# Will this change to a Trainium2 kernel pass its check?

The kernel runs 4 model parts in a row (lintf, samvit, mingru, tinystar) on the 8 cores of one Trainium2 chip. It is written with Tile and Bass and kept as a source tree under src/, which a build step joins into one file. The check builds it, runs it in the instruction-level simulator with the race detector on, and compares the outputs with a reference. The source before the change passes.

## The change

~~~diff
--- a/src/common/stream.py
+++ b/src/common/stream.py
@@ -1,5 +1,7 @@
+from src.common.isa import F32
 from src.common.lanes import Mark
 RING = 24
+IN_FLIGHT = 1_100_000
 class Batch:
     def __init__(self, name, loads, queue="sync"):
         self.name, self.loads, self.queue = name, loads, queue
@@ -10,7 +12,7 @@
         self.order, self.issued = [], 0
         self.begin()
     def begin(self):
-        self.count, self.live, self.done = [0] * RING, {}, []
+        self.count, self.live, self.done, self.flying = [0] * RING, {}, [], []
     def add(self, batches):
         self.order += batches
     def add_first(self, batches):
@@ -32,15 +34,27 @@
         if self.count[slot]:
             engine.wait_ge(self.ring[slot], self.count[slot])
         for dst, src in batch.loads:
+            self.count[slot] += 16
+            if batch.queue == "sync":
+                self.make_room(size_of(dst), Mark(self.ring[slot], self.count[slot]))
             engine.dma_start(out=dst, in_=src).then_inc(self.ring[slot], 16)
-        self.count[slot] += 16 * len(batch.loads)
         mark = self.live[batch.name] = Mark(self.ring[slot], self.count[slot])
         self.done += [(mark, dst) for dst, _ in batch.loads]
         return mark
+    def make_room(self, size, mark):
+        while self.flying and sum(n for n, _ in self.flying) + size > IN_FLIGHT:
+            _, oldest = self.flying.pop(0)
+            self.nc.sync.wait_ge(oldest.sem, oldest.count)
+        self.flying.append((size, mark))
     def mark(self, *names):
         return [self.live.get(n) for n in names]
     def finish(self, done):
         for mark, ap in self.done:
             t = ap.tensor
             done.setdefault((mark.sem, mark.count), []).append(t[tuple(slice(None) for _ in t.shape)])
+def size_of(ap):
+    n = 4 if ap.dtype == F32 else 2
+    for k in ap.shape:
+        n *= k
+    return n
 
--- a/src/common/vectors.py
+++ b/src/common/vectors.py
@@ -9,6 +9,8 @@
     if joined:
         return [src[0:512, :].rearrange("(p k) n -> p k n", k=4), src[512:768, :].rearrange("(p k) n -> p k n", k=2)]
     return src.rearrange("(p k) n -> p k n", p=128)
+def pieces(tile, src, first, last, step):
+    return [(tile[:, k : k + step, :], src[:, k : k + step, :]) for k in range(first, last, step)]
 def wide_loads(vectors, stack):
     return [(stack[i : i + 1, : v.shape[0]], v.rearrange("(a n) -> a n", a=1)) for i, v in enumerate(vectors)]
 def tall_loads(vectors, stack):
--- a/src/lintf/loads.py
+++ b/src/lintf/loads.py
@@ -1,5 +1,5 @@
 from src.common.stream import Batch
-from src.common.vectors import tall_loads, tiled, wide_loads
+from src.common.vectors import pieces, tall_loads, tiled, wide_loads
 from src.lintf import config as C
 def batches(p):
     i, t = (lambda n: p.ins["lintf_" + n]), p.t
@@ -18,6 +18,6 @@
     ups = [Batch(f"l.up{k}", [(t("l.up")[:, k, :], up[:, k, :])]) for k in range(4)]
     vec = wide_loads([i(n) for n in C.WIDE_M], t("l.wide_m")) + tall_loads([i("b_mup")], t("l.tall"))
     out += [ups[0], Batch("l.vec", vec), Batch("l.rows2", rows[3:]), *ups[1:]]
-    out += [Batch(f"l.down{c}", [(t("l.down")[:, 8 * c : 8 * c + 8, :], down[:, 8 * c : 8 * c + 8, :])]) for c in range(2)]
+    out += [Batch(f"l.down{c}", pieces(t("l.down"), down, 8 * c, 8 * c + 8, 4)) for c in range(2)]
     return out
 
--- a/src/mingru/loads.py
+++ b/src/mingru/loads.py
@@ -1,9 +1,10 @@
 from src.common.stream import Batch
-from src.common.vectors import tall_loads, tiled
+from src.common.vectors import pieces, tall_loads, tiled
 from src.mingru import config as C
 def batches(p):
     i, t = (lambda n: p.ins["mingru_" + n]), p.t
-    plain = lambda name, src: Batch("m." + name, [(t("m." + name), i(src).rearrange("(k p) n -> p k n", p=128))])
+    plain = lambda name, src: Batch("m." + name, pieces(t("m." + name), i(src).rearrange("(k p) n -> p k n", p=128), 0, i(src).shape[0] // 128, 4))
+    split = lambda name, src: Batch("m." + name, pieces(t("m." + name), tiled(i(src)), 0, 4, 1))
     w = lambda name, src: Batch("m." + name, [(t("m." + name), tiled(i(src)))])
     row = lambda n: i(n).rearrange("(a n) -> a n", a=1)
     small = Batch("m.vec", tall_loads([i("b_u"), i("b_f")], t("m.vec")) + [
@@ -12,5 +13,5 @@
         (t("m.gm"), row("g_m").to_broadcast([C.ROWS, C.WIDTH])),
     ])
     own = [small, w("wf", "w_f"), w("wu", "w_u"), w("wy", "w_y"), plain("wo", "w_o")]
-    return own, [w("gate", "w_mgate"), w("up", "w_mup"), plain("down", "w_mdown")]
+    return own, [split("gate", "w_mgate"), split("up", "w_mup"), plain("down", "w_mdown")]
 
--- a/src/samvit/loads.py
+++ b/src/samvit/loads.py
@@ -1,6 +1,6 @@
 from concourse import bass
 from src.common.stream import Batch
-from src.common.vectors import tall_loads, tiled, wide_loads
+from src.common.vectors import pieces, tall_loads, tiled, wide_loads
 from src.samvit import config as C
 def batches(p, core):
     i, t = (lambda n: p.ins["samvit_" + n]), p.t
@@ -18,9 +18,9 @@
         w("wv", "w_v"),
         Batch("s.own", [(t("s.own"), pick(half))]),
         Batch("s.far", [(t("s.far"), pick(1 - half))]),
-        *[Batch(f"s.up{c}", [(t("s.up")[:, 2 * c : 2 * c + 2, :], up[:, 2 * c : 2 * c + 2, :])]) for c in range(3)],
+        *[Batch(f"s.up{c}", pieces(t("s.up"), up, 2 * c, 2 * c + 2, 1)) for c in range(3)],
     ]
     return first, [
-        *[Batch(f"s.down{c}", [(t("s.down")[:, 6 * c : 6 * c + 6, :], down[:, 6 * c : 6 * c + 6, :])]) for c in range(2)],
+        *[Batch(f"s.down{c}", pieces(t("s.down"), down, 6 * c, 6 * c + 6, 2)) for c in range(2)],
     ]
 
~~~

## Review

The diff makes the sync queue wait on older loads once more than 1,100,000 bytes are in flight, and it splits batches into pieces that share one ring semaphore. This look reads src/common/stream.py, where the ring is allocated and begin and add are defined: which engine issues loads, and what does the slot wait cover?

~~~text
$ cat -n src/common/stream.py | sed -n '1,60p'
1	from src.common.lanes import Mark
2	RING = 24
3	class Batch:
4	    def __init__(self, name, loads, queue="sync"):
5	        self.name, self.loads, self.queue = name, loads, queue
6	class Stream:
7	    def __init__(self, program):
8	        self.nc = program.nc
9	        self.ring = [program.tc.alloc_semaphore(f"load{i}") for i in range(RING)]
10	        self.order, self.issued = [], 0
11	        self.begin()
12	    def begin(self):
13	        self.count, self.live, self.done = [0] * RING, {}, []
14	    def add(self, batches):
15	        self.order += batches
16	    def add_first(self, batches):
17	        self.order[:0] = batches
18	    def through(self, name, after=None):
19	        self.hold(after)
20	        while True:
21	            batch = self.order.pop(0)
22	            self.issue(batch)
23	            if batch.name == name:
24	                return
25	    def hold(self, mark):
26	        if mark is not None:
27	            self.nc.sync.wait_ge(mark.sem, mark.count)
28	    def issue(self, batch):
29	        slot = self.issued % RING
30	        self.issued += 1
31	        engine = getattr(self.nc, batch.queue)
32	        if self.count[slot]:
33	            engine.wait_ge(self.ring[slot], self.count[slot])
34	        for dst, src in batch.loads:
35	            engine.dma_start(out=dst, in_=src).then_inc(self.ring[slot], 16)
36	        self.count[slot] += 16 * len(batch.loads)
37	        mark = self.live[batch.name] = Mark(self.ring[slot], self.count[slot])
38	        self.done += [(mark, dst) for dst, _ in batch.loads]
39	        return mark
40	    def mark(self, *names):
41	        return [self.live.get(n) for n in names]
42	    def finish(self, done):
43	        for mark, ap in self.done:
44	            t = ap.tensor
45	            done.setdefault((mark.sem, mark.count), []).append(t[tuple(slice(None) for _ in t.shape)])
~~~

Issue takes the engine from batch.queue; its slot wait covers the whole count of the slot's earlier batch, whereas make_room waits on one load's own count, partial where siblings follow it. Hazard one is a partial count that sibling loads can reach; hazard two is a wait that blocks sync. From Batch, Stream and the begin, through and hold methods: where are batches built and issued, and on which queues?

~~~text
$ grep -rnE 'Batch\(|Stream\(|\.through\(|\.issue\(|\.begin\(|\.hold\(|\.add\(\[?|add_first\(|queue=|stream\.' src
src/tinystar/query.py:11:    columns(p, t("t.cols"), parts, 3, p.stream.mark("t.vec"), p.act)
src/tinystar/query.py:14:    pool.after(p.stream.mark("t.vec")).tensor_copy(t("t.sel"), t("t.pick"))
src/tinystar/query.py:39:    p.stream.through("t.down", after=hT)
src/tinystar/query.py:81:    p.bank[bank].free = p.dve.after(m, p.stream.mark("t.vn")).tensor_copy(dst, src)
src/tinystar/mlp.py:12:    m = turned_product(p, p.bank[1], t("t.wo"), [(k, t("t.mT")[:, k, :]) for k in range(6)], B, 6, [mT, p.stream.mark("t.wo")], onto=True)
src/tinystar/mlp.py:28:    hid = up_gelu(p, t("t.hid"), x, t("t.up"), t("t.cols"), C.BIAS_UP, (0, 1, 2), h2s.there, [p.stream.mark("t.up")] * 3, per_bank=1)
src/tinystar/mlp.py:31:        steps = [(t("t.sel"), t("t.x1")[:, C.COLS[c]]), bias_row(p, t("t.eighth"), C.ROW_DOWN, C.COLS[c], C.TOTAL)] + [(t("t.hid")[:, j, :], t("t.down")[:, j, C.COLS[c]], hid[j], p.stream.mark("t.down")) for j in range(3)]
src/tinystar/loads.py:25:    plain = lambda name, src: Batch("t." + name, [(t("t." + name), i(src).rearrange("(k p) n -> p k n", p=128))])
src/tinystar/loads.py:29:        Batch("t.vec", wide_loads([i(n) for n in C.WIDE], t("t.wide")) + tall_loads([i(n) for n in C.TALL], t("t.tall")) + [
src/tinystar/loads.py:37:        Batch("t.kn", cache(p, core, "k", t("t.kn"))),
src/tinystar/loads.py:38:        Batch("t.vn", cache(p, core, "v", t("t.vn"))),
src/tinystar/loads.py:40:    first = [Batch("t.wq", split(t("t.wq"), "w_q")), Batch("t.wk", split(t("t.wk")[:, :, 0, :], "w_k")), Batch("t.wv", split(t("t.wv"), "w_v"))]
src/tinystar/loads.py:41:    return *own, first, [plain("wo", "w_o"), Batch("t.up", [(t("t.up"), tiled(i("w_up")))]), plain("down", "w_down")]
src/tinystar/attend.py:41:            lane = p.pe.after(m, p.stream.mark("t.vn"), v if j == 5 else None, p.bank[MIX].free)
src/samvit/mlp.py:23:        x1 = chain(p, out, [(other[:, k, :], t("s.far")[:, k, C.COLS[c]]) for k in range(3)], [heads.there, p.stream.mark("s.far")], part="next")
src/samvit/mlp.py:46:    p.stream.through("t.kn", after=h2[0])
src/samvit/mlp.py:47:    hid = up_gelu(p, t("s.hid"), t("s.h2T"), t("s.up"), t("s.cols"), C.BIAS_UP, (0, 1, 6, 7), h2, [p.stream.mark("s.up0", "s.up1", "s.up2")] * 3)
src/samvit/mlp.py:50:        steps += [(t("s.hid")[:, j, :], t("s.down")[:, j, C.COLS[c]], hid[j], p.stream.mark(f"s.down{j // 6}")) for j in range(12)]
src/samvit/loads.py:7:    w = lambda name, src: Batch("s." + name, list(zip((t("s." + name)[:, 0:4, :], t("s." + name)[:, 4:6, :]), tiled(i(src), joined=True))))
src/samvit/loads.py:13:        Batch("s.vec", wide_loads([i(n) for n in C.WIDE], t("s.wide")) + tall_loads([i(n) for n in C.TALL], t("s.tall"))),
src/samvit/loads.py:14:        Batch("s.rows", wide_loads([i(n) for n in C.ROWS], t("s.rows"))),
src/samvit/loads.py:15:        Batch("s.hank", [(t("s.hank"), bass.AP(i("pos_bias").tensor, 384, [[1, 128], [1023, 6], [1, 128]]))]),
src/samvit/loads.py:19:        Batch("s.own", [(t("s.own"), pick(half))]),
src/samvit/loads.py:20:        Batch("s.far", [(t("s.far"), pick(1 - half))]),
src/samvit/loads.py:21:        *[Batch(f"s.up{c}", [(t("s.up")[:, 2 * c : 2 * c + 2, :], up[:, 2 * c : 2 * c + 2, :])]) for c in range(3)],
src/samvit/loads.py:24:        *[Batch(f"s.down{c}", [(t("s.down")[:, 6 * c : 6 * c + 6, :], down[:, 6 * c : 6 * c + 6, :])]) for c in range(2)],
src/samvit/attend.py:13:    columns(p, p.t("s.cols"), parts, 1, p.stream.mark("s.vec"), p.act)
src/samvit/attend.py:50:    p.stream.through("s.up2", after=hT[0])
src/schedule.py:32:    p.stream.add_first(first[:2] + m_own[:1] + [vec])
src/schedule.py:34:        p.stream.add(batches)
src/schedule.py:39:    p.dve.after(p.stream.mark("t.vec")).tensor_scalar(p.t("t.eighth"), p.t("t.rows")[0:2, :], 0.125, None, ALU.mult)
src/schedule.py:44:        p.stream.add(l_loads.batches(p))
src/schedule.py:48:            p.stream.through("l.up0")
src/schedule.py:51:            p.stream.through("t.vec")
src/schedule.py:56:            p.stream.through("l.down1", after=states.here)
src/schedule.py:60:            p.stream.through("s.far", after=rows.here)
src/schedule.py:67:            p.stream.through("s.down1", after=heads.here)
src/schedule.py:71:            p.stream.through("m.gate", after=halves.here)
src/schedule.py:76:            p.stream.through("m.up", after=pieces.here)
src/schedule.py:81:            p.stream.through("m.down", after=trail.here)
(88 lines in all)
~~~

The grep showed where batches are built and src/schedule.py driving add and through, with holds ahead of many groups; no line with a queue argument appeared among the lines printed, though output was cut at 40 of 88. Following add_first and through into src/schedule.py: in what order do the batches issue, and is begin or clearing placed between them?

~~~text
$ cat -n src/schedule.py | sed -n '18,95p'
18	from src.samvit import plan as s_plan
19	from src.samvit import scores as s_scores
20	from src.tinystar import attend as t_attend
21	from src.tinystar import keys as t_keys
22	from src.tinystar import loads as t_loads
23	from src.tinystar import mlp as t_mlp
24	from src.tinystar import plan as t_plan
25	from src.tinystar import query as t_query
26	from src.tinystar import total as t_total
27	PLAN = [*consts.PLAN, *slots.PLAN, *l_plan.PLAN, *s_plan.PLAN, *m_plan.PLAN, *t_plan.PLAN]
28	def fill(p, core):
29	    first, second = s_loads.batches(p, core)
30	    m_own, m_late = m_loads.batches(p)
31	    vec, kn, vn, t_first, t_late = t_loads.batches(p, core)
32	    p.stream.add_first(first[:2] + m_own[:1] + [vec])
33	    for batches in (first[2:], second, m_own[1:], [kn], m_late, t_first, [vn], t_late):
34	        p.stream.add(batches)
35	def ahead(p):
36	    s_attend.ahead(p)
37	    m_scan.ahead(p)
38	    t_query.ahead(p)
39	    p.dve.after(p.stream.mark("t.vec")).tensor_scalar(p.t("t.eighth"), p.t("t.rows")[0:2, :], 0.125, None, ALU.mult)
40	def run(tc, ins, outs):
41	    with ExitStack() as stack, tc.manual_schedule():
42	        p = Program(tc, ins, outs, PLAN, stack)
43	        t, nc = p.t, p.nc
44	        p.stream.add(l_loads.batches(p))
45	        side = nc.vector.snap(nc.vector.partition_id() // 4)
46	        p.gathered = slots.gathered(p)
47	        with p.section("lintf"):
48	            p.stream.through("l.up0")
49	            core = nc.sync.partition_id()
50	            fill(p, core)
51	            p.stream.through("t.vec")
52	            consts.make(p)
53	            nc.gpsimd.remote_dma_hostgen_rebase()
54	            k, mine = l_attend.stage(p)
55	            states = exchange.gather(p, "states", t("l.states"), t("l.mine").rearrange("p j f -> p (j f)"), mine)
56	            p.stream.through("l.down1", after=states.here)
57	            y = l_mlp.stage(p, l_mix.stage(p, k, states, ahead))
58	            warm.spin(p, 0, 10)
59	            rows = exchange.swap(p, "rows", t("l.pair")[:, 0, :], t("l.pair")[:, 1, :], y)
60	            p.stream.through("s.far", after=rows.here)
61	        with p.section("samvit"):
62	            s_attend.prepare(p)
63	            qk, v = s_attend.stage(p, side)
64	            m_windows.prepare(p)
65	            mT = s_scores.stage(p, qk, v)
66	            heads = exchange.swap(p, "heads", t("s.other"), t("s.mT").rearrange("p j r -> p (j r)"), mT)
67	            p.stream.through("s.down1", after=heads.here)
68	            s_mlp.early(p, mT)
69	            part = s_mlp.stage(p, heads)
70	            halves = exchange.scatter(p, "halves", t("s.halves"), t("s.part"), part, "R (m S j) c -> S (R m j) c", m=4, j=4)
71	            p.stream.through("m.gate", after=halves.here)
72	        with p.section("mingru"):
73	            p.act.engine.preload_act_table(FN.Silu)
74	            piece, y1 = m_windows.stage(p, None)
75	            pieces = exchange.gather(p, "pieces", t("m.pieces"), t("m.piece").rearrange("p k r -> p (k r)"), piece)
76	            p.stream.through("m.up", after=pieces.here)
77	            t_keys.turn(p, range(0, 12), (4, 5, 6, 7), t_keys.double(p))
78	            warm.spin(p, 1, 7)
79	            g = m_scan.stage(p, pieces)
80	            trail = exchange.scatter(p, "trail", t("m.gT"), t("m.g"), g)
81	            p.stream.through("m.down", after=trail.here)
82	            m_mlp.early(p)
83	            warm.spin(p, 1, 12)
84	            m_mlp.stage(p, trail)
85	            exchange.to_first(p, "outs", [(p.gathered["y0"], t("l.pair")[:, 1, :]), (p.gathered["y1"], t("m.y1"))], y1)
86	        with p.section("tinystar"):
87	            t_query.prepare(p)
88	            p.stream.through("t.vn")
89	            q, k, v = t_query.stage(p)
90	            exchange.gather(p, "y2", p.gathered["y2"], t("m.y2"), None)
91	            mT = t_attend.stage(p, q, k, v)
92	            h2 = t_mlp.project(p, mT)
93	            h2s = exchange.gather(p, "h2s", t("t.h2s"), t("t.h2T").rearrange("p k r -> p (k r)"), h2)
94	            warm.spin(p, 6, 12)
95	            p.stream.hold(h2s.here)
~~~

The batch list and the samvit hunk also lie in src/samvit/loads.py, where line 7 zips two loads per weight and lines 13 and 14 build multi-load batches. This look reads the whole file: how many loads does each batch hold, in what order, and which views serve as destinations whose sizes enter make_room?

~~~text
$ cat -n src/samvit/loads.py | sed -n '1,30p'
1	from concourse import bass
2	from src.common.stream import Batch
3	from src.common.vectors import tall_loads, tiled, wide_loads
4	from src.samvit import config as C
5	def batches(p, core):
6	    i, t = (lambda n: p.ins["samvit_" + n]), p.t
7	    w = lambda name, src: Batch("s." + name, list(zip((t("s." + name)[:, 0:4, :], t("s." + name)[:, 4:6, :]), tiled(i(src), joined=True))))
8	    half = core // 4
9	    halves = i("w_o").rearrange("(a k p) n -> a p k n", a=2, p=128)
10	    pick = lambda a: halves[bass.ds(a, 1), :, :, :].rearrange("a p k n -> (a p) k n")
11	    up, down = tiled(i("w_up")), i("w_down").rearrange("(k p) n -> p k n", p=128)
12	    first = [
13	        Batch("s.vec", wide_loads([i(n) for n in C.WIDE], t("s.wide")) + tall_loads([i(n) for n in C.TALL], t("s.tall"))),
14	        Batch("s.rows", wide_loads([i(n) for n in C.ROWS], t("s.rows"))),
15	        Batch("s.hank", [(t("s.hank"), bass.AP(i("pos_bias").tensor, 384, [[1, 128], [1023, 6], [1, 128]]))]),
16	        w("wq", "w_q"),
17	        w("wk", "w_k"),
18	        w("wv", "w_v"),
19	        Batch("s.own", [(t("s.own"), pick(half))]),
20	        Batch("s.far", [(t("s.far"), pick(1 - half))]),
21	        *[Batch(f"s.up{c}", [(t("s.up")[:, 2 * c : 2 * c + 2, :], up[:, 2 * c : 2 * c + 2, :])]) for c in range(3)],
22	    ]
23	    return first, [
24	        *[Batch(f"s.down{c}", [(t("s.down")[:, 6 * c : 6 * c + 6, :], down[:, 6 * c : 6 * c + 6, :])]) for c in range(2)],
25	    ]
~~~

Schedule lines 48 to 81 give through calls; those with after= hold sync on a mark, those at lines 48 and 51 do not; no begin shows there, though p.section opens phases. In samvit, s.vec, s.rows and each w batch put several loads on one ring semaphore. From Stream.begin, finish and Program: where are begin, finish and semaphore clears called, and does section reset them?

~~~text
$ grep -rnE 'stream\.(begin|finish|issue)|def section|Stream\(|sem_clear|clear_semaphore|\.clear\(|reset|nc\.sync|queue' src
src/schedule.py:49:            core = nc.sync.partition_id()
src/common/outputs.py:2:    p.nc.sync.dma_start(out=out.rearrange("(r p) f -> p r f", p=128), in_=gathered)
src/common/outputs.py:7:        p.nc.sync.dma_start(out=rows[first : first + count, j, :, :], in_=mine[at : at + count, j, :, :])
src/common/stream.py:4:    def __init__(self, name, loads, queue="sync"):
src/common/stream.py:5:        self.name, self.loads, self.queue = name, loads, queue
src/common/stream.py:27:            self.nc.sync.wait_ge(mark.sem, mark.count)
src/common/stream.py:31:        engine = getattr(self.nc, batch.queue)
src/common/program.py:20:        self.stream = Stream(self)
src/common/program.py:25:    def section(self, name):
src/common/program.py:33:            self.stream.begin()
src/common/program.py:36:            self.stream.finish(done)
~~~

The samvit batches and their views are now known, and schedule line 44 puts the lintf batches first, so their loads begin the in-flight list. This look reads src/lintf/loads.py, changed by the diff: how many loads and which views does each batch there hold before l.up0 and through l.down1, in issue order?

~~~text
$ cat -n src/lintf/loads.py | sed -n '1,30p'
1	from src.common.stream import Batch
2	from src.common.vectors import tall_loads, tiled, wide_loads
3	from src.lintf import config as C
4	def batches(p):
5	    i, t = (lambda n: p.ins["lintf_" + n]), p.t
6	    w = lambda name, src: Batch("l." + name, [(t("l." + name), tiled(i(src)))])
7	    rows = wide_loads([i(n) for n in C.ROWS], t("l.rows"))
8	    out = [
9	        Batch("l.x", [(t("l.x"), i("x"))]),
10	        Batch("l.wide_a", wide_loads([i(n) for n in C.WIDE_A], t("l.wide_a")), "scalar"),
11	        Batch("l.rows", rows[:3], "scalar"),
12	        w("wk", "w_k"),
13	        w("wv", "w_v"),
14	        w("wq", "w_q"),
15	        w("wo", "w_o"),
16	    ]
17	    up, down = tiled(i("w_mup")), i("w_mdown").rearrange("(k p) n -> p k n", p=128)
18	    ups = [Batch(f"l.up{k}", [(t("l.up")[:, k, :], up[:, k, :])]) for k in range(4)]
19	    vec = wide_loads([i(n) for n in C.WIDE_M], t("l.wide_m")) + tall_loads([i("b_mup")], t("l.tall"))
20	    out += [ups[0], Batch("l.vec", vec), Batch("l.rows2", rows[3:]), *ups[1:]]
21	    out += [Batch(f"l.down{c}", [(t("l.down")[:, 8 * c : 8 * c + 8, :], down[:, 8 * c : 8 * c + 8, :])]) for c in range(2)]
22	    return out
~~~

The lengths behind size_of come from tile shapes in the PLAN lists that schedule line 27 joins, and the loads name tiles with the prefixes l., s., m. and t. Sizes decide when the oldest load's mark is popped. This look greps src/lintf: what shapes and types do the load destinations have?

~~~text
$ grep -rnE '"l\.(up|down|rows|tall|wide|wide_m|w[a-z]*|x[a-z]*|vec|c[a-z]*|own|pair|q[a-z]*|k[a-z]*)"|^[A-Z_, ]+ = ' src/lintf
src/lintf/mix.py:8:ALL = slice(0, 512)
src/lintf/mix.py:9:RESIDUAL = 7
src/lintf/mix.py:14:        steps = cols_by(t("l.hT"), t("l.wq"), s) + [bias_col(p, t("l.rows"), C.ROW_Q, s, 128)]
src/lintf/mix.py:15:        m = chain(p, bank.ap[:, s], steps, p.stream.mark("l.wq"))
src/lintf/mix.py:19:    parts = [(t("l.wide_m"), FOUR), (t("l.tall"), [slice(0, 128)])]
src/lintf/mix.py:20:    columns(p, t("l.cols")[:, 8:32], parts, 0, p.stream.mark("l.vec"), p.act)
src/lintf/mix.py:21:    bias = bias_row(p, t("l.rows"), C.ROW_O, ALL, 128)
src/lintf/mix.py:22:    return chain(p, p.bank[RESIDUAL].ap, [(t("ident"), t("l.x")), bias], [p.bank[RESIDUAL].free, p.stream.mark("l.rows2")], part="first")
src/lintf/mix.py:56:    return chain(p, p.bank[RESIDUAL].ap, rows_by(p.t("l.mT"), p.t("l.wo"), ALL), [mT, p.stream.mark("l.wo")], part="next")
src/lintf/config.py:1:EPS = 1e-5
src/lintf/config.py:2:FLOOR = 1e-6
src/lintf/config.py:3:GAIN, BIAS = range(2)
src/lintf/config.py:4:NORM_A, NORM_M, BIAS_UP = 0, 8, 16
src/lintf/config.py:5:ROW_K, ROW_V, ROW_Q, ROW_O, ROW_DOWN = range(5)
src/lintf/config.py:6:WIDE_A, WIDE_M = ("g_a", "b_a"), ("g_m", "b_m")
src/lintf/config.py:7:ROWS = ("b_k", "b_v", "b_q", "b_o", "b_mdown")
src/lintf/mlp.py:11:    t, cols, bank = p.t, p.t("l.cols"), p.bank[RESIDUAL]
src/lintf/mlp.py:13:    xn = centred(p, t("l.xn"), bank.ap, t("mean"), t("root")[:, 0:1], root)
src/lintf/mlp.py:15:    low, high = turn(p, t("l.xn"), (4, 5), (FOUR[0:2], FOUR[2:4]), xn)
src/lintf/mlp.py:31:    hid = up_gelu(p, t("l.hid"), t("l.h2T"), t("l.up"), t("l.cols"), C.BIAS_UP, (0, 1, 2, 3), h2, [p.stream.mark("l.up0", "l.up1", "l.up2", "l.up3")] * 4)
src/lintf/mlp.py:32:    steps = [(t("l.hid")[:, j, :], t("l.down")[:, j, :], hid[j], p.stream.mark(f"l.down{j // 8}")) for j in range(16)]
src/lintf/mlp.py:33:    m = chain(p, bank.ap, [bias_row(p, t("l.rows"), C.ROW_DOWN, ALL, 128)] + steps, bank.free, part="next")
src/lintf/mlp.py:34:    return p.dve.after(m).tensor_copy(t("l.pair")[:, 1, :], bank.ap)
src/lintf/plan.py:3:A, M = "l_attend", "l_mlp"
src/lintf/plan.py:4:PLAN = [
src/lintf/plan.py:7:        ("l.tall", (16, 128), BF16),
src/lintf/plan.py:8:        ("l.cols", (128, 32), F32),
src/lintf/plan.py:9:        ("l.rows", (5, 512), BF16),
src/lintf/plan.py:11:    *pack("recv", 16640, (A, M), [("l.wide_m", (2, 512), BF16)]),
src/lintf/plan.py:13:        ("l.wk", (128, 4, 512), BF16),
src/lintf/plan.py:14:        ("l.wv", (128, 4, 512), BF16),
src/lintf/plan.py:15:        ("l.wq", (128, 4, 512), BF16),
src/lintf/plan.py:16:        ("l.wo", (128, 4, 512), BF16),
src/lintf/plan.py:17:        ("l.up", (128, 4, 2048), BF16),
src/lintf/plan.py:18:        ("l.down", (128, 16, 512), BF16),
src/lintf/plan.py:21:        ("l.x", (128, 512), BF16),
src/lintf/plan.py:22:        ("l.xn", (128, 512), BF16),
src/lintf/plan.py:26:        ("l.k", (128, 512), BF16),
src/lintf/loads.py:7:    rows = wide_loads([i(n) for n in C.ROWS], t("l.rows"))
src/lintf/loads.py:9:        Batch("l.x", [(t("l.x"), i("x"))]),
(56 lines in all)
~~~

The grep put the begin and finish calls at src/common/program.py lines 33 and 36; its match list showed no clear in src. The lintf loads give l.up1 and l.up3 the size 128 x 2048 x 2 = 524288 bytes, against a limit of 1100000. In program.py, is begin run per section or once, and are ring semaphores reset with it?

~~~text
$ cat -n src/common/program.py | sed -n '1,60p'
1	from contextlib import contextmanager
2	from src.common.arena import Arena
3	from src.common.lanes import EPOCH, Lane
4	from src.common.stream import Stream
5	class Bank:
6	    def __init__(self, ap):
7	        self.ap, self.free = ap, None
8	class Program:
9	    def __init__(self, tc, ins, outs, plan, stack):
10	        self.tc, self.nc = tc, tc.nc
11	        nc = tc.nc
12	        self.ins = {k: v[tuple(slice(None) for _ in v.shape)] for k, v in ins.items()}
13	        self.outs = [v[:, :] for v in outs]
14	        engines = dict(pe=nc.tensor, act=nc.scalar, dve=nc.vector, pool=nc.gpsimd)
15	        self.lanes = {k: Lane(k, e, tc.alloc_semaphore("lane_" + k)) for k, e in engines.items()}
16	        self.pe, self.act, self.dve, self.pool = (self.lanes[k] for k in engines)
17	        self.arena = Arena(tc, plan, stack)
18	        self.pairs = self.arena.pairs
19	        self.bank = [Bank(self.pairs[i // 2][:, i % 2, :]) for i in range(8)]
20	        self.stream = Stream(self)
21	        self.entered = False
22	    def t(self, name):
23	        return self.arena.ap(name)
24	    @contextmanager
25	    def section(self, name):
26	        done = {}
27	        EPOCH[0] += 1
28	        with self.tc.tile_critical(name=name, done=done):
29	            for lane in self.lanes.values():
30	                lane.begin()
31	            for bank in self.bank:
32	                bank.free = None
33	            self.stream.begin()
34	            self.finished, self.foreign = {}, []
35	            yield
36	            self.stream.finish(done)
37	            for sem, count, ap in self.foreign:
38	                done.setdefault((sem, count), []).append(whole(ap))
39	            for lane in self.lanes.values():
40	                assert lane.covered, f"{name}: the last instructions of {lane.name} raise nothing"
41	                if lane.count:
42	                    late = [whole(a) for n, a in lane.touched.items() if n not in self.finished]
43	                    done.setdefault((lane.sem, lane.count), []).extend(late)
44	            for tensor, mark in self.finished.values():
45	                done.setdefault((mark.sem, mark.count), []).append(tensor)
46	    def finish(self, ap, mark):
47	        self.finished[ap.tensor.name] = (whole(ap), mark)
48	def whole(ap):
49	    t = ap.tensor
50	    return t[tuple(slice(None) for _ in t.shape)]
~~~

Schedule line 32 and lintf lines 20 and 21 order s.vec, s.rows, m.vec and t.vec after l.up0 and before l.vec and l.up1, so small loads from multi-load batches stand ahead of l.up1 in the in-flight list. Their marks, but for the last of each batch, are partial counts. In the docs, what do the pages say on semaphore races and DMA completion order?

~~~text
$ grep -rnE '[Ss]emaphore race|race detector|out of order|different increments|completion order|in any order|partial|same queue' docs
(library or docs, not printed)
~~~

This look turns to the checker itself, because whether the partial count fires rests on how it treats several DMA increments on one semaphore. The diff makes make_room wait with wait_ge on such counts. In lib/concourse, where is a semaphore race defined or reported, and which lines describe DMA queues' ordering?

~~~text
$ grep -rnE '[Ss]emaphore race|[Ss]em(aphore)?_?[Rr]ace|ambiguous|race.*semaphore|semaphore.*race' lib/concourse
(library or docs, not printed)
~~~

Section calls begin once per section (program.py line 33), and flying restarts there as count does. The docs grep pointed to docs/trainium-docs/engines/05-dma-engines.md lines 97 and 425 to 427, the lib grep to lib/concourse/race_detector.pyi line 42, SemaphoreRace. Read the stub: does it define how several DMA increments against one waited count are judged?

~~~text
$ cat -n lib/concourse/race_detector.pyi | sed -n '1,80p'
(library or docs, not printed)
~~~

The stub names SemaphoreRace without stating its rule, so that stayed unshown. By lintf lines 19 to 21 l.vec has three loads on one slot, and up3 forces l.up1 out of the FIFO, hence l.vec's first mark, 16, after its siblings were issued. Following docs/trainium-docs/engines/05-dma-engines.md line 97: do DMAs of one queue complete in issue order?

~~~text
$ cat -n docs/trainium-docs/engines/05-dma-engines.md | sed -n '97,150p'
(library or docs, not printed)
~~~

The last lines say that a DMA is split over up to 16 engines finishing independently, each engine used adding 1, and that for HWDGE the issuing sequencer writes the unused engines' share at once, so completion is not atomic per load. A count of 16 on a semaphore with sibling loads pending can thus mix increments. The detector's own rule, which the stub did not state, remains open. Does the check report a semaphore race?

## Verdict

1. The change makes sync wait on the oldest in-flight load above 1,100,000 bytes, with a mark per load, and splits batches into pieces. Before, marks and slot waits used a batch's full count (stream.py 32-37).
2. Deadlock: in the diff the new waits name loads already issued on sync, so they likely cannot block for ever; closed on those lines.
3. Section reset: program.py 33 calls begin once per section, resetting flying and count together; whether the hardware count is cleared with it was not read, but the old code had the same dependence. Open, weighed low.
4. Partial counts: l.vec (lintf/loads.py 19-20) holds three loads, two from WIDE_M and one tall, on one ring semaphore, with marks 16, 32 and 48. Line 20 issues l.rows2 and l.up1 to l.up3 after it. Each up is 128 x 2048 x 2 = 524288 bytes; three make 1572864, above the limit. So by l.up3 the FIFO pops l.up1 and, before it, l.vec's first load: a wait for 16 while all three loads have been issued. s.vec, issued earlier, is likely hit first in the same way.
5. Increments of the siblings can meet that wait: the DMA page, lines 147-150, has a DMA's engines finish independently and, for HWDGE with fewer than 16 engines used, the rest of the 16 written at once. Nothing orders the siblings' increments after the wait. The detector's rule was not printed, but SemaphoreRace exists (race_detector.pyi 42). This weighs most: semaphore race.

Forecast: semaphore race.

## The check

~~~text
tile_stack_lintf_samvit_mingru_tinystar.py: 46 modules, 1575 lines
E   concourse.bass_interp.WorkerRaceCondition: Worker process crashed during simulation: 1 (exit code 1), 2 (exit code 1), 3 (exit code 1), 4 (exit code 1), 5 (exit code 1), 6 (exit code 1), 7 (exit code 1), 8 (exit code 1)
E   Worker 1 raised bass_rust.SemaphoreRace: SP (I-317) waits for semaphore $113 load8 >= 16, which can be met by SP (I-162) (incremented it to 16) and also by SP (I-168) (incremented it to 112): on hardware the wait may pass after either.
E   (The other workers' errors are in this exception's `raised`, and on stderr.)
1 failed
~~~

## Finding the cause

The check answered that it does report SemaphoreRace: SP waits for load8 >= 16, which both the first s.vec load and the load raising it to 112 can meet. The cure waits for the highest issued count of a slot. From mark.sem in make_room: how are Mark objects defined, and do other batches name a queue besides sync?

~~~text
$ grep -rnE 'Mark =|class Mark|namedtuple|"scalar"|"gpsimd"|"vector"|"sync"' src
src/common/stream.py:6:    def __init__(self, name, loads, queue="sync"):
src/common/stream.py:38:            if batch.queue == "sync":
src/common/lanes.py:2:class Mark:
src/lintf/loads.py:10:        Batch("l.wide_a", wide_loads([i(n) for n in C.WIDE_A], t("l.wide_a")), "scalar"),
src/lintf/loads.py:11:        Batch("l.rows", rows[:3], "scalar"),
~~~

This look follows the pieces helper in the diff, whose plain form divides i(src).shape[0] by 128 in steps of 4 and whose split form covers 0 to 4. From the mingru batches m.wo, m.down, m.gate and m.up: what shapes do these tiles have, so that every row is loaded and none beyond the tile?

~~~text
$ grep -rnE '"m\.(wo|down|gate|up|wf|wu|wy|vec|gm)"' src/mingru/plan.py
6:        ("m.vec", (2, 128), BF16),
10:        ("m.gm", (40, 512), BF16),
15:        ("m.wy", (128, 4, 128), BF16),
16:        ("m.wu", (128, 4, 128), BF16),
17:        ("m.wf", (128, 4, 128), BF16),
18:        ("m.wo", (128, 8, 512), BF16),
21:        ("m.gate", (128, 4, 1536), BF16),
22:        ("m.up", (128, 4, 1536), BF16),
23:        ("m.down", (128, 12, 512), BF16),
~~~

The message's 112 / 16 gives seven loads on load8, and it names the instructions I-162, I-168 and I-317. This look follows those names into the log: which source lines does check.log give for the waiting and incrementing instructions, and does another worker report a different pair?

~~~text
$ grep -rnE 'SemaphoreRace|RaceCondition|I-277|I-162|I-168|stream.py' check.log
29:bass_rust.SemaphoreRace: SP (I-317) waits for semaphore $113 load8 >= 16, which can be met by SP (I-162) (incremented it to 16) and also by SP (I-168) (incremented it to 112): on hardware the wait may pass after either.
43:bass_rust.SemaphoreRace: SP (I-317) waits for semaphore $113 load8 >= 16, which can be met by SP (I-162) (incremented it to 16) and also by SP (I-168) (incremented it to 112): on hardware the wait may pass after either.
57:bass_rust.SemaphoreRace: SP (I-317) waits for semaphore $113 load8 >= 16, which can be met by SP (I-162) (incremented it to 16) and also by SP (I-168) (incremented it to 112): on hardware the wait may pass after either.
71:bass_rust.SemaphoreRace: SP (I-317) waits for semaphore $113 load8 >= 16, which can be met by SP (I-162) (incremented it to 16) and also by SP (I-168) (incremented it to 112): on hardware the wait may pass after either.
85:bass_rust.SemaphoreRace: SP (I-317) waits for semaphore $113 load8 >= 16, which can be met by SP (I-162) (incremented it to 16) and also by SP (I-168) (incremented it to 112): on hardware the wait may pass after either.
99:bass_rust.SemaphoreRace: SP (I-317) waits for semaphore $113 load8 >= 16, which can be met by SP (I-162) (incremented it to 16) and also by SP (I-168) (incremented it to 112): on hardware the wait may pass after either.
113:bass_rust.SemaphoreRace: SP (I-317) waits for semaphore $113 load8 >= 16, which can be met by SP (I-162) (incremented it to 16) and also by SP (I-168) (incremented it to 112): on hardware the wait may pass after either.
127:bass_rust.SemaphoreRace: SP (I-317) waits for semaphore $113 load8 >= 16, which can be met by SP (I-162) (incremented it to 16) and also by SP (I-168) (incremented it to 112): on hardware the wait may pass after either.
141:E   concourse.bass_interp.WorkerRaceCondition: Worker process crashed during simulation: 1 (exit code 1), 2 (exit code 1), 3 (exit code 1), 4 (exit code 1), 5 (exit code 1), 6 (exit code 1), 7 (exit code 1), 8 (exit code 1)
142:E   Worker 1 raised bass_rust.SemaphoreRace: SP (I-317) waits for semaphore $113 load8 >= 16, which can be met by SP (I-162) (incremented it to 16) and also by SP (I-168) (incremented it to 112): on hardware the wait may pass after either.
~~~

Besides the sync default, the grep showed a queue argument at lintf/loads.py lines 10 and 11 alone, did not show Mark's fields, and check.log repeats one pair of instructions on every printed race line. The m.wo, m.gate, m.up and m.down shapes fit the pieces. Does a wait for a slot's highest issued count cure the race without opening another fault?

The message names SP's wait for load8 >= 16. Counting Batches in the order of lintf/loads.py 9-20 and schedule.py 32, with l.x at slot 0, s.vec takes slot 8; its seven loads raise load8 to 112, which is 16 x 7. They are issued together, with nothing waited between them. Later, once the sizes in flying and the next load together exceed IN_FLIGHT, make_room in src/common/stream.py pops the first s.vec entry and waits for its mark, 16, after its six siblings have been issued too. The added line that builds Mark(self.ring[slot], self.count[slot]) per load, together with the wait on oldest.count, sets it off. The patch awaits a popped entry at the highest count so far issued on its semaphore and retires its siblings with it.

~~~diff
--- a/src/common/stream.py
+++ b/src/common/stream.py
@@ -43,8 +43,9 @@
         return mark
     def make_room(self, size, mark):
         while self.flying and sum(n for n, _ in self.flying) + size > IN_FLIGHT:
-            _, oldest = self.flying.pop(0)
-            self.nc.sync.wait_ge(oldest.sem, oldest.count)
+            sem = self.flying[0][1].sem
+            self.nc.sync.wait_ge(sem, max(m.count for _, m in self.flying if m.sem is sem))
+            self.flying = [(n, m) for n, m in self.flying if m.sem is not sem]
         self.flying.append((size, mark))
     def mark(self, *names):
         return [self.live.get(n) for n in names]
~~~

The check likely passes: each make_room wait names the full count issued so far on its semaphore, further loads on that semaphore are issued by sync after the wait, and the current load is not yet in flying, so the wait can end. The in-flight limit and the pieces remain.

~~~text
tile_stack_lintf_samvit_mingru_tinystar.py: 46 modules, 1576 lines
Relative error of output 0 in the simulator: 2.730e-03
Relative error of output 1 in the simulator: 4.127e-03
Relative error of output 2 in the simulator: 5.179e-03
Relative error of output 3 in the simulator: 6.184e-03
1 passed
~~~

## Why

In src/common/stream.py the change gave each sync load its own mark, and the new make_room had the sync queue wait for the oldest one. The seven loads of s.vec share one ring semaphore, load8, and were issued with no wait between them. When make_room later popped the first of them, SP waited for load8 >= 16. The check raised SemaphoreRace: the increment to 16 could meet that wait, and so could the one to 112. The patch waits instead for the highest count in flying on that semaphore and removes its entries together; limit and pieces stayed, and the check passed.

In these runs, a load-semaphore wait in stream.py below the count already issued on it failed, while waits there for the full count issued so far held, before the change and after the patch.

Read before the verdict: src/common/stream.py:1-60, src/schedule.py:18-95, src/samvit/loads.py:1-30, src/lintf/loads.py:1-30, src/common/program.py:1-60, lib/concourse/race_detector.pyi:1-80, docs/trainium-docs/engines/05-dma-engines.md:97-150.
